# Will this change to a Trainium2 kernel pass its check?

The kernel runs 3 model parts in a row (starcoder3, gmlpb, pe) on the 8 cores of one Trainium2 chip. It is written with Tile and Bass and kept as a source tree under src/, which a build step joins into one file. The check builds it, runs it in the instruction-level simulator with the race detector on, and compares the outputs with a reference. The source before the change passes.

## The change

~~~diff
--- a/src/gmlpb/features.py
+++ b/src/gmlpb/features.py
@@ -30,30 +30,40 @@
             out, bias = m[f"gm_u{i}"][:], k.vec(f"gm_bv{b}", i)[0:size]
             k.over(k.ACT.mark(k.act.activation(out, psum, ACT.Gelu_apprx_tanh, bias=bias, scale=1.0)), 4 + i, f"gm_u{i}")
 def normalize(k, b):
-    m = k.mem
+    m, roots = k.mem, []
     with section(k, f"gm_normalize{b}"):
         mv = m["small"][:, 0 : 2 * TILES].rearrange("p (t s) -> p t s", s=2)
-        for t in range(TILES):
-            done = k.DVE.mark(k.dve.bn_aggr(mv[:, t, :], m[f"gm_allstats{b}"][:, :, t, :]))
-        k.DVE.wait(done)
-        k.DVE.wait(inverse_root(k, mv[:, :, 1]))
-        for t in range(TILES):
-            args = mv[:, t, 0:1], mv[:, t, 1:2], OP.subtract, OP.mult
-            done = k.DVE.mark(k.dve.tensor_scalar(m["gm_n"][:, t, :], m["gm_v"][:, t, :], *args))
-        k.over(done, "gm_n")
+        for half in range(2):
+            tiles = range(2 * half, 2 * half + 2)
+            for t in tiles:
+                done = k.DVE.mark(k.dve.bn_aggr(mv[:, t, :], m[f"gm_allstats{b}"][:, :, t, :]))
+            k.DVE.wait(done)
+            roots.append(inverse_root(k, mv[:, tiles.start : tiles.stop, 1]))
+        for half in range(2):
+            k.DVE.wait(roots[half])
+            for i in range(2):
+                t = 2 * half + i
+                args = mv[:, t, 0:1], mv[:, t, 1:2], OP.subtract, OP.mult
+                done = k.DVE.mark(k.dve.tensor_scalar(m[f"gm_n{half}"][:, i, :], m["gm_v"][:, t, :], *args))
+            k.over(done, f"gm_n{half}")
 def mix(k, b):
     m = k.mem
     with section(k, f"gm_mix{b}"):
-        for i, (first, size) in enumerate(BLOCKS):
-            psum = k.bank(4 + i)[0:size, :]
-            for t in range(TILES):
-                n, w = m["gm_n"][:, t, first : first + size], m[f"gm_wposT{b}"][:, t, :]
-                last = k.pe.matmul(psum, n, w, start=t == 0, stop=t == TILES - 1)
-            k.DVE.wait(k.PE.mark(last))
-            z, c, gain = m[f"gm_z{i}"][:], m[f"gm_c{b}{i}"][:], k.vec(f"gm_gs{b}", i)[0:size]
-            k.over(k.DVE.mark(k.dve.scalar_tensor_tensor(z, psum, gain, c, OP.mult, OP.add)), 4 + i)
-            k.DVE.wait_own()
-            k.over(k.DVE.mark(k.dve.tensor_tensor(z, z, m[f"gm_u{i}"][:], OP.mult)), f"gm_z{i}")
+        for half in range(2):
+            for i, (first, size) in enumerate(BLOCKS):
+                psum = k.bank(4 + i)[0:size, :]
+                for j in range(2):
+                    n, w = m[f"gm_n{half}"][:, j, first : first + size], m[f"gm_wposT{b}"][:, 2 * half + j, :]
+                    last = k.pe.matmul(psum, n, w, start=half + j == 0, stop=half + j == 2)
+                if half:
+                    gate(k, b, i, size, psum, k.PE.mark(last))
+def gate(k, b, i, size, psum, ready):
+    m = k.mem
+    k.DVE.wait(ready)
+    z, c, gain = m[f"gm_z{i}"][:], m[f"gm_c{b}{i}"][:], k.vec(f"gm_gs{b}", i)[0:size]
+    k.over(k.DVE.mark(k.dve.scalar_tensor_tensor(z, psum, gain, c, OP.mult, OP.add)), 4 + i)
+    k.DVE.wait_own()
+    k.over(k.DVE.mark(k.dve.tensor_tensor(z, z, m[f"gm_u{i}"][:], OP.mult)), f"gm_z{i}")
 def parts(k, b, t, banks):
     m, bank = k.mem, banks.take(k.PE)
     psum = k.bank(bank)
--- a/src/gmlpb/plan.py
+++ b/src/gmlpb/plan.py
@@ -25,7 +25,8 @@
     at("gm_h0", [128, KT, 8, ROWS], BF16, low, ("gm_0", "gm_1"))
     at("gm_h1", [128, KT, 8, ROWS], BF16, RD + 25600, ("gm_0", "gm_1"))
     at("gm_v", [128, TILES, OWN], BF16, low + 4096, ("gm_0", "gm_1"))
-    at("gm_n", [128, TILES, OWN], BF16, low + 5632, ("gm_0", "gm_1"))
+    for half in range(2):
+        at(f"gm_n{half}", [128, 2, OWN], BF16, low + 5632 + 768 * half, ("gm_0", "gm_1"))
     at("gm_u0", [128, 512], BF16, low + 7168, ("gm_0", "gm_1"))
     at("gm_u1", [64, 512], BF16, low + 8192, ("gm_0", "gm_1"))
     at("gm_z0", [128, 512], BF16, low + 9216, ("gm_0", "gm_1"))
~~~

## Review

The diff splits gm_n into gm_n0 and gm_n1 and splits normalize and mix by halves. In the changed file src/gmlpb/features.py, what stands around normalize and mix, which imports and constants do they use, and which other functions there touch gm_v, gm_allstats or banks 4 and 5?

~~~text
$ cat -n src/gmlpb/features.py | sed -n '1,80p'
1	from src.common.kern import ACT, OP
2	from src.common.norm_rows import inverse_root
3	from src.common.order import Ring, section
4	from src.common.rows import by_tile, natural
5	from src.gmlpb.config import BLOCKS, KT, OWN, P, TILES
6	def gates(k, b):
7	    m = k.mem
8	    with section(k, f"gm_gates{b}"):
9	        for t in range(TILES):
10	            psum = k.bank(t)[:, 0:OWN]
11	            k.pe.matmul(psum, m["ones"][0:1, :], m[f"gm_bg{b}"][:], start=True, stop=False)
12	            for kt in range(KT):
13	                h = m[f"gm_h{b}"][:, kt, 2 * t : 2 * t + 2, :].rearrange("q c r -> q (c r)")
14	                last = k.pe.matmul(psum, h, m[f"gm_wg{b}"][:, kt, :], start=False, stop=kt == KT - 1)
15	            k.ACT.wait(k.PE.mark(last))
16	            ready = k.ACT.mark(k.act.activation(m["gm_v"][:, t, :], psum, ACT.Gelu_apprx_tanh))
17	            k.over(ready, t)
18	            k.DVE.wait(ready)
19	            done = k.DVE.mark(k.dve.bn_stats(m["gm_stats"][:, t, :], m["gm_v"][:, t, :]))
20	        k.over(done, "gm_stats")
21	def values(k, b):
22	    m = k.mem
23	    with section(k, f"gm_values{b}"):
24	        for i, (first, size) in enumerate(BLOCKS):
25	            psum = k.bank(4 + i)[0:size, :]
26	            for kt in range(KT):
27	                w, h = m[f"gm_wv{b}"][:, kt, first : first + size], natural(m[f"gm_h{b}"][:, kt, :, :], 0, TILES)
28	                last = k.pe.matmul(by_tile(psum), w, h, start=kt == 0, stop=kt == KT - 1)
29	            k.ACT.wait(k.PE.mark(last))
30	            out, bias = m[f"gm_u{i}"][:], k.vec(f"gm_bv{b}", i)[0:size]
31	            k.over(k.ACT.mark(k.act.activation(out, psum, ACT.Gelu_apprx_tanh, bias=bias, scale=1.0)), 4 + i, f"gm_u{i}")
32	def normalize(k, b):
33	    m = k.mem
34	    with section(k, f"gm_normalize{b}"):
35	        mv = m["small"][:, 0 : 2 * TILES].rearrange("p (t s) -> p t s", s=2)
36	        for t in range(TILES):
37	            done = k.DVE.mark(k.dve.bn_aggr(mv[:, t, :], m[f"gm_allstats{b}"][:, :, t, :]))
38	        k.DVE.wait(done)
39	        k.DVE.wait(inverse_root(k, mv[:, :, 1]))
40	        for t in range(TILES):
41	            args = mv[:, t, 0:1], mv[:, t, 1:2], OP.subtract, OP.mult
42	            done = k.DVE.mark(k.dve.tensor_scalar(m["gm_n"][:, t, :], m["gm_v"][:, t, :], *args))
43	        k.over(done, "gm_n")
44	def mix(k, b):
45	    m = k.mem
46	    with section(k, f"gm_mix{b}"):
47	        for i, (first, size) in enumerate(BLOCKS):
48	            psum = k.bank(4 + i)[0:size, :]
49	            for t in range(TILES):
50	                n, w = m["gm_n"][:, t, first : first + size], m[f"gm_wposT{b}"][:, t, :]
51	                last = k.pe.matmul(psum, n, w, start=t == 0, stop=t == TILES - 1)
52	            k.DVE.wait(k.PE.mark(last))
53	            z, c, gain = m[f"gm_z{i}"][:], m[f"gm_c{b}{i}"][:], k.vec(f"gm_gs{b}", i)[0:size]
54	            k.over(k.DVE.mark(k.dve.scalar_tensor_tensor(z, psum, gain, c, OP.mult, OP.add)), 4 + i)
55	            k.DVE.wait_own()
56	            k.over(k.DVE.mark(k.dve.tensor_tensor(z, z, m[f"gm_u{i}"][:], OP.mult)), f"gm_z{i}")
57	def parts(k, b, t, banks):
58	    m, bank = k.mem, banks.take(k.PE)
59	    psum = k.bank(bank)
60	    for i in range(2):
61	        last = k.pe.matmul(psum, m[f"gm_z{i}"][:, P * t : P * t + P], m[f"gm_wout{b}{i}"][:], start=i == 0, stop=i == 1)
62	    line, copy = ((k.ACT, k.act.copy), (k.DVE, k.dve.tensor_copy))[t % 2]
63	    line.wait(k.PE.mark(last))
64	    point = line.mark(copy(m[f"gm_part{t}"][:], psum))
65	    banks.free(point)
66	    k.over(point, f"gm_part{t}")
67	    return point
68	def output(k, b):
69	    with section(k, f"gm_output{b}"):
70	        banks = Ring(range(4))
71	        for t in range(TILES):
72	            parts(k, b, t, banks)
73	        banks.over(k)
~~~

Lines 32 to 56 of features.py show the old normalize and mix: mix itself holds no PE wait on gm_n, and inverse_root comes from src/common/norm_rows.py (line 2). gm_v is read at line 42 and gm_allstats at line 37; gates writes gm_v, values uses banks 4 and 5. What does inverse_root write, on which engine, with which temporaries, and does it wait between its steps when called twice?

~~~text
$ cat -n src/common/norm_rows.py | sed -n '1,50p'
1	from src.common.kern import OP
2	EPS = 1e-5
3	def row_stats(k, x, stats, mv, ready=None, eps=EPS):
4	    dve, (rows, width) = k.DVE, x.shape
5	    n = width // 512
6	    for i in range(n):
7	        dve.wait(ready[i] if ready else None)
8	        dve.mark(k.dve.bn_stats(stats[:rows, i, :], x[:, 512 * i : 512 * i + 512]))
9	    dve.wait_own()
10	    dve.mark(k.dve.bn_aggr(mv[:rows, :], stats[:rows, 0:n, :]))
11	    dve.wait_own()
12	    return inverse_root(k, mv[:rows, 1:2], eps)
13	def inverse_root(k, variance, eps=EPS):
14	    rows, cols = variance.shape
15	    k.POOL.wait(k.DVE.mark(k.dve.tensor_scalar(variance, variance, eps, None, OP.add)))
16	    return k.POOL.mark(k.pool.tensor_tensor(variance, variance, k.mem["minus_half"][:rows, :cols], OP.pow))
17	def center_scale(k, out, x, mv, ready, pieces=1):
18	    k.DVE.wait(ready)
19	    rows, width = x.shape
20	    n = width // pieces
21	    points = []
22	    for i in range(pieces):
23	        cols = slice(n * i, n * i + n)
24	        args = mv[:rows, 0:1], mv[:rows, 1:2], OP.subtract, OP.mult
25	        points.append(k.DVE.mark(k.dve.tensor_scalar(out[:, cols], x[:, cols], *args)))
26	    return points
~~~

Features.py line 3 imports section and Ring from src/common/order.py, and normalize and mix end with k.over calls whose bookkeeping was not shown there. What does section do with tile names such as gm_n0 and gm_n1?

~~~text
$ cat -n src/common/order.py | sed -n '1,60p'
1	from contextlib import contextmanager
2	class Line:
3	    def __init__(self, k, engine, name):
4	        self.k, self.engine, self.count = k, engine, 0
5	        self.sem = k.tc.alloc_semaphore(name)
6	    def mark(self, instruction):
7	        instruction.then_inc(self.sem, 1)
8	        self.count += 1
9	        return self, self.count, self.k.section_id
10	    def wait(self, *points):
11	        for point in points:
12	            if isinstance(point, list):
13	                self.wait(*point)
14	            elif point and point[2] == self.k.section_id:
15	                self.engine.wait_ge(point[0].sem, point[1])
16	    def wait_own(self):
17	        self.engine.wait_ge(self.sem, self.count)
18	class Ring:
19	    def __init__(self, buffers):
20	        self.buffers, self.credit, self.turn, self.at = list(buffers), [None] * len(buffers), 0, 0
21	    def take(self, writer):
22	        self.at = self.turn % len(self.buffers)
23	        self.turn += 1
24	        writer.wait(self.credit[self.at])
25	        return self.buffers[self.at]
26	    def free(self, points, at=None):
27	        self.credit[self.at if at is None else at] = points
28	    def over(self, k):
29	        for name, points in zip(self.buffers, self.credit):
30	            if points:
31	                k.over(points, name)
32	@contextmanager
33	def section(k, name):
34	    k.section_id += 1
35	    for line in k.lines:
36	        line.count = 0
37	    k.touched, k.listed, done = {}, {}, {}
38	    with k.tc.tile_critical(name=name, done=done):
39	        yield
40	        for name, tensor in k.touched.items():
41	            points = k.listed.get(name) or [(line, line.count) for line in k.lines if line.count]
42	            for point in points:
43	                done.setdefault((point[0].sem, point[1]), []).append(tensor[:])
44	        for line in k.lines:
45	            if line.count:
46	                done.setdefault((line.sem, line.count), [])
47	    k.touched = k.listed = None
~~~

norm_rows.py lines 13 to 16 show an in-place DVE add on the variance, a POOL wait on that mark, then a POOL power with no wait after it; order.py lines 40 to 43 hand each touched tensor its listed points, else the counts of the lines. Where in src/ are gm_n, minus_half, small, touched, listed, over and the arena's at set or named?

~~~text
$ grep -rnE 'gm_n\b|"gm_n|minus_half|"small"|\btouched\b|\blisted\b|def over|def at\b|def bank|normalize\(|features\.|[^_]mix\(|startswith' src
src/starcoder3/attend.py:29:        self.att = Attention(k, Ring([0, 1]), weights, turned, Ring([2, 3]), k.mem["small"])
src/starcoder3/ln1.py:9:        small = m["small"]
src/starcoder3/ln1.py:14:        scaled = center_scale(k, n[:], m["sc_x"][:], m["small"][:, 48:50], None, pieces=2)
src/starcoder3/residual.py:12:    x1, stats = m[f"sc_x1{chunk.name}"], m["small"][0:rows, 16 + 6 * j : 22 + 6 * j]
src/starcoder3/residual.py:19:    rows, mv = chunk.rows, k.mem["small"][:, 52:54]
src/starcoder3/residual.py:21:        k.DVE.mark(k.dve.bn_aggr(mv[:rows, :], k.mem["small"][:rows, 16:52].rearrange("p (n s) -> p n s", s=6)))
src/starcoder3/residual.py:25:    x1, n, mv = k.mem[f"sc_x1{chunk.name}"], k.mem[f"sc_n2{chunk.name}"], k.mem["small"][:, 52:54]
src/pe/owned.py:27:    m, small = k.mem, k.mem["small"]
src/pe/enter.py:7:        small = k.mem["small"]
src/pe/enter.py:13:        (ready,) = center_scale(k, m["pe_n"][:], m["gm_y"][0:ROWS, :], m["small"][:, 48:50], None)
src/pe/attend.py:23:    att, banks = Attention(k, Ring([0, 1]), weights, turned, Ring([2, 3]), m["small"]), Ring([5, 6, 7])
src/schedule.py:18:GAPS = {"upA": 0, "low": 3, "gm_norm": 1, "gm_h": 3, "gm_stats": 2, "gm_parts": 2}
src/common/kern.py:15:        self.section_id, self.touched, self.listed = 0, None, None
src/common/kern.py:23:        if self.touched is not None:
src/common/kern.py:24:            self.touched[name] = tensor
src/common/kern.py:25:    def over(self, points, *names):
src/common/kern.py:29:                self.listed[name] = points
src/common/kern.py:33:    def bank(self, i):
src/common/kern.py:36:    def bank16(self, i):
src/common/norm_rows.py:16:    return k.POOL.mark(k.pool.tensor_tensor(variance, variance, k.mem["minus_half"][:rows, :cols], OP.pow))
src/common/order.py:28:    def over(self, k):
src/common/order.py:37:    k.touched, k.listed, done = {}, {}, {}
src/common/order.py:40:        for name, tensor in k.touched.items():
src/common/order.py:41:            points = k.listed.get(name) or [(line, line.count) for line in k.lines if line.count]
src/common/order.py:47:    k.touched = k.listed = None
src/common/setup.py:13:    at("small", [128, 64], F32, offset + 1024, ("start", "end"))
src/common/setup.py:14:    at("minus_half", [128, 8], F32, offset + 1280, ("start", "end"))
src/common/setup.py:20:        k.POOL.mark(k.pool.memset(m["minus_half"][:], -0.5))
src/common/attention.py:52:    def over(self):
src/gmlpb/layer.py:23:    k.rest.fill("gm_norm")
src/gmlpb/layer.py:30:    features.gates(k, b)
src/gmlpb/layer.py:34:    features.values(k, b)
src/gmlpb/layer.py:38:    features.normalize(k, b)
src/gmlpb/layer.py:39:    features.mix(k, b)
src/gmlpb/layer.py:40:    features.output(k, b)
src/gmlpb/rows.py:9:        small = k.mem["small"]
src/gmlpb/rows.py:15:        (ready,) = center_scale(k, m["gm_rows_n"][:], x(), m["small"][0:ROWS, 48:50], None)
src/gmlpb/plan.py:28:    at("gm_n", [128, TILES, OWN], BF16, low + 5632, ("gm_0", "gm_1"))
src/gmlpb/features.py:32:def normalize(k, b):
src/gmlpb/features.py:34:    with section(k, f"gm_normalize{b}"):
(45 lines in all)
~~~

The grep shows small [128, 64] and minus_half [128, 8] in setup.py lines 13 and 14, and touched and listed set by kern.py lines 15 to 29; the list was cut at 40 of 45 lines. From kern.py: what does k.mem mark as touched, does over merge repeated names or overwrite, and how are bank tiles and the engine lines set up?

~~~text
$ cat -n src/common/kern.py | sed -n '1,60p'
1	from concourse import mybir
2	from src.common.arena import Arena
3	from src.common.order import Line
4	BF16, F32 = mybir.dt.bfloat16, mybir.dt.float32
5	OP, ACT = mybir.AluOpType, mybir.ActivationFunctionType
6	AX = mybir.AxisListType
7	CORES = 8
8	EVERYONE = [list(range(CORES))]
9	class Kern:
10	    def __init__(self, tc, ins, outs):
11	        self.tc, self.nc, self.ins, self.outs = tc, tc.nc, ins, outs
12	        nc = tc.nc
13	        self.pe, self.act, self.dve, self.pool, self.sp = nc.tensor, nc.scalar, nc.vector, nc.gpsimd, nc.sync
14	        self.pid = nc.sync.partition_id()
15	        self.section_id, self.touched, self.listed = 0, None, None
16	        self.mem = Arena(nc, self.touch)
17	        self.banks = [nc.alloc_psum_tensor(f"bank{i}", [128, 512], F32) for i in range(8)]
18	        self.ring, self.turn = list(range(8)), 0
19	        engines = (("pe", nc.tensor), ("act", nc.scalar), ("dve", nc.vector), ("pool", nc.gpsimd))
20	        self.lines = [Line(self, engine, name + "_line") for name, engine in engines]
21	        self.PE, self.ACT, self.DVE, self.POOL = self.lines
22	    def touch(self, name, tensor):
23	        if self.touched is not None:
24	            self.touched[name] = tensor
25	    def over(self, points, *names):
26	        points = points if isinstance(points, list) else [points]
27	        if all(point[2] == self.section_id for point in points):
28	            for name in names:
29	                self.listed[name] = points
30	    def affine(self, name, tile):
31	        i = ("g_a", "b_a", "g_m", "b_m").index(name)
32	        return self.mem["sc_affine"][:, i, tile : tile + 1]
33	    def bank(self, i):
34	        self.touch(i, self.banks[i])
35	        return self.banks[i][:]
36	    def bank16(self, i):
37	        return self.bank(i).bitcast(BF16)
38	    def next_bank(self):
39	        self.turn += 1
40	        return self.ring[(self.turn - 1) % len(self.ring)]
~~~

From the diff hunk at src/gmlpb/plan.py: who else lies in bytes low + 5632 to low + 7168, and over which lifetimes?

~~~text
$ cat -n src/gmlpb/plan.py | sed -n '1,60p'
1	from src.common.kern import BF16, F32
2	from src.gmlpb.config import KT, OWN, ROWS, TILES
3	from src.starcoder3.plan import RA, RB, RC, RD, SLOT
4	def place(k, places):
5	    at, end = k.mem.place, places["end"]
6	    for b in range(2):
7	        last = f"gm_{b}"
8	        slot, wide, small = RC + SLOT * b + 1024, RC + SLOT * (2 + b) + 1024, RC + SLOT * 4 + 1024
9	        at(f"gm_wg{b}", [128, KT, OWN], BF16, slot, ("sc_upA", last))
10	        at(f"gm_wv{b}", [128, KT, OWN], BF16, slot + 1536, ("sc_upA", last))
11	        at(f"gm_wout{b}0", [128, 512], BF16, slot + 3072, ("sc_upA", last))
12	        at(f"gm_wout{b}1", [64, 512], BF16, slot + 4096, ("sc_upA", last))
13	        at(f"gm_wposT{b}", [128, TILES, 512], BF16, wide, ("sc_upA", last))
14	        at(f"gm_c{b}1", [64, 512], BF16, wide + 4096, ("sc_upA", last))
15	        at(f"gm_c{b}0", [128, 512], BF16, small + 1024 * b, ("sc_upA", last))
16	        at(f"gm_rowsum{b}", [1, 512], BF16, small + 2048 + 1024 * b, ("sc_upA", "gm_1"))
17	        at(f"gm_wpos{b}", [128, TILES, 512], BF16, RB + SLOT * (3 + b) + 1024, ("sc_upA", "sc_upB"))
18	    for b in range(2):
19	        at(f"gm_bg{b}", [1, OWN], BF16, end + 1024 + 384 * b, ("start", "gm_1"))
20	        at(f"gm_bs{b}", [1, OWN], BF16, end + 1792 + 384 * b, ("start", "gm_1"))
21	        at(f"gm_bo{b}", [ROWS, 512], BF16, places["bias0"] + 1024 * b, ("sc_upA", "gm_1"))
22	        at(f"gm_wperm{b}", [128, TILES, 512], BF16, RB + SLOT * (0 if b == 0 else 2) + 1024, ("sc_upA", "sc_upB"))
23	        at(f"gm_bp{b}", [1, 512], BF16, RB + SLOT * (3 + b) + 5120, ("sc_upA", "sc_upB"))
24	    low, high = RA, RA + 12800
25	    at("gm_h0", [128, KT, 8, ROWS], BF16, low, ("gm_0", "gm_1"))
26	    at("gm_h1", [128, KT, 8, ROWS], BF16, RD + 25600, ("gm_0", "gm_1"))
27	    at("gm_v", [128, TILES, OWN], BF16, low + 4096, ("gm_0", "gm_1"))
28	    at("gm_n", [128, TILES, OWN], BF16, low + 5632, ("gm_0", "gm_1"))
29	    at("gm_u0", [128, 512], BF16, low + 7168, ("gm_0", "gm_1"))
30	    at("gm_u1", [64, 512], BF16, low + 8192, ("gm_0", "gm_1"))
31	    at("gm_z0", [128, 512], BF16, low + 9216, ("gm_0", "gm_1"))
32	    at("gm_z1", [64, 512], BF16, low + 10240, ("gm_0", "gm_1"))
33	    at("gm_stats", [128, TILES, 6], F32, low + 11264, ("gm_0", "gm_1"))
34	    at("gm_allstats0", [128, 8, TILES, 6], F32, low + 11360, ("gm_0", "gm_1"))
35	    at("gm_allstats1", [128, 8, TILES, 6], F32, RD + 33792, ("gm_0", "gm_1"))
36	    at("gm_x", [ROWS, 512], F32, high, ("gm_0", "gm_1"))
37	    at("gm_rows_n", [ROWS, 512], BF16, high + 2048, ("gm_0", "gm_1"))
38	    at("gm_h_own", [128, KT, ROWS], BF16, high + 3072, ("gm_0", "gm_1"))
39	    for t in range(TILES):
40	        at(f"gm_part{t}", [128, 512], BF16, high + 3584 + 1024 * t, ("gm_0", "gm_1"))
41	        at(f"gm_recv0{t}", [128, 512], BF16, high + 7680 + 1024 * t, ("gm_0", "gm_1"))
42	        at(f"gm_recv1{t}", [128, 512], BF16, RD + 29696 + 1024 * t, ("gm_0", "gm_1"))
43	    at("gm_y", [ROWS, 512], BF16, high + 16384, ("gm_1", "end"))
~~~

The grep pointed to layer.py lines 23 to 40 for the call order gates, values, normalize, mix, output. What runs between these calls, and what else on DVE, POOL or the banks 4 and 5 stands between normalize and mix?

~~~text
$ cat -n src/gmlpb/layer.py | sed -n '1,50p'
1	from src.common.exchange import meeting
2	from src.common.order import section
3	from src.common.root import Output
4	from src.common.setup import turn_vectors
5	from src.gmlpb import features, loads, positions, rows
6	from src.gmlpb.config import ROWS, TILES
7	from src.pe import enter
8	from src.pe import layer as pe_layer
9	from src.pe.config import SCALE
10	def vectors(k):
11	    with section(k, "gm_vectors"):
12	        turn_vectors(k, 1, 5, scaled=[("pe_b_q", SCALE)])
13	def weights(k):
14	    for b in range(2):
15	        k.stream.send(loads.w_in(k, b) + loads.w_out(k, b) + [loads.positions(k, b)])
16	    k.stream.send(loads.late_biases(k))
17	def buffers(k, b):
18	    m = k.mem
19	    return [m[f"gm_h{b}"][:], m[f"gm_allstats{b}"][:]] + [m[f"gm_recv{b}{t}"][:] for t in range(TILES)]
20	def block(k, b, x, meet, late):
21	    m = k.mem
22	    rows.stats(k, b, x)
23	    k.rest.fill("gm_norm")
24	    rows.turn(k, b, x)
25	    meet.gather(m[f"gm_h{b}"][:], m["gm_h_own"][:], "R q b t -> S q b R t")
26	    rows.add_bias(k, b, x)
27	    k.rest.fill("gm_h")
28	    if b == 0:
29	        positions.constants(k, 1)
30	    features.gates(k, b)
31	    stats, all_ = m["gm_stats"][:].rearrange("p t s -> p (t s)"), m[f"gm_allstats{b}"][:]
32	    meet.gather(all_.rearrange("p c t s -> p c (t s)"), stats, "R p f -> S p R f")
33	    late()
34	    features.values(k, b)
35	    if b:
36	        enter.tables(k)
37	    k.rest.fill("gm_stats")
38	    features.normalize(k, b)
39	    features.mix(k, b)
40	    features.output(k, b)
41	    for t in range(TILES):
42	        meet.scatter_rows(m[f"gm_recv{b}{t}"][:], m[f"gm_part{t}"][:])
43	    k.rest.fill("gm_parts")
44	def run(k):
45	    m = k.mem
46	    low = Output(k, "y0_low", lambda t: m["sc_y0"][16 * t : 16 * t + 16, :], 512, k.outs[0][:, 0:512], range(5))
47	    outs = buffers(k, 0) + buffers(k, 1) + k.rest.buffers(range(3)) + [low.all[:]]
48	    with meeting(k, outs) as meet:
49	        block(k, 0, lambda: m["sc_y0"][0:ROWS, :], meet, lambda: low.send(meet))
50	        pe_layer.early_loads(k)
~~~

plan.py lines 27 to 29 put gm_v at low + 4096, gm_n at low + 5632 and gm_u0 at low + 7168 with lifetimes gm_0 to gm_1; kern.py lines 25 to 29 overwrite the points per name; layer.py lines 37 to 40 run normalize, mix and output in turn. From kern.py line 16 and plan.py line 5: does Arena refuse overlaps, order reuse by name, or set lifetimes between phases?

~~~text
$ cat -n src/common/arena.py | sed -n '1,60p'
1	import math
2	from concourse import mybir
3	from src.stages import WHEN
4	SLAB = 207 * 1024
5	class Placed:
6	    def __init__(self, name, handle, touch):
7	        self.name, self.handle, self.touch, self.shape = name, handle, touch, handle.shape
8	    def __getitem__(self, key):
9	        self.touch(self.name, self.handle)
10	        return self.handle[key]
11	class Arena:
12	    def __init__(self, nc, touch):
13	        self.nc, self.touch = nc, touch
14	        self.base = -(-nc.sbuf_base // 32) * 32
15	        nc.alloc_sbuf_tensor("arena", [128, SLAB], mybir.dt.uint8)
16	        self.placed, self.tensors = [], {}
17	    def place(self, name, shape, dtype, offset, life):
18	        size, life = math.prod(shape[1:]) * mybir.dt.size(dtype), (WHEN[life[0]], WHEN[life[1]])
19	        assert offset % 32 == 0 and offset + size <= SLAB, (name, offset, size)
20	        for other, at, length, lives in self.placed:
21	            apart = at + length <= offset or offset + size <= at or lives[1] < life[0] or life[1] < lives[0]
22	            assert apart, f"{name} {offset, size, life} meets {other} {at, length, lives}"
23	        self.placed.append((name, offset, size, life))
24	        handle = self.nc.alloc_sbuf_tensor_at(name, list(shape), dtype, offset=self.base + offset)
25	        self.tensors[name] = Placed(name, handle, self.touch)
26	    def __getitem__(self, name):
27	        return self.tensors[name]
~~~

The section entry stays open, since order.py line 38 passes done to tile_critical. Which file and lines in lib/concourse define tile_critical and handle its done map, so that the waits at entry and the release at exit can be read?

~~~text
$ grep -rnE 'tile_critical|\bdone\b' lib/concourse
(library or docs, not printed)
~~~

arena.py lines 17 to 23 assert disjoint placements and allow reuse through lifetimes; the grep pointed to lib/concourse/tile_rust.pyi lines 302 and 849 for tile_critical and its done argument. From order.py line 38: what does the contract say of entry waits, of tensors listed under done, and of points that are not the last on a semaphore?

~~~text
$ cat -n lib/concourse/tile_rust.pyi | sed -n '845,920p'
(library or docs, not printed)
~~~

The stub at tile_rust.pyi lines 845 to 855 gives only the signature, so entry waits and early points under done were not shown. From order.py line 38, and from the POOL power and DVE statistics that now lie in neighbouring bytes of small: what do the docs say on tile_critical with done, race detector granularity, and two open accumulation groups in different PSUM banks?

~~~text
$ grep -rnE 'tile_critical|done=|granularit|race detector|accumulation group|start=True|in place' docs
(library or docs, not printed)
~~~

The grep pointed to docs/trainium-docs/programming-models/02-tile.md lines 118 to 160 for sections with done; detector granularity did not show, and 01-tensor-engine.md line 23 ties start to clearing the written flags. From order.py line 38: at which point do the engines wait for tiles such as gm_n0 and gm_n1, and how do early points and shared semaphores count?

~~~text
$ cat -n docs/trainium-docs/programming-models/02-tile.md | sed -n '118,172p'
(library or docs, not printed)
~~~

02-tile.md, in its part on `done=`, answers the question: Tile makes a body instruction wait for what came before on the tensors that it uses (line 153), listed values count from the section's entry (147), and a wait_ge of the body on a listed semaphore is raised by what that semaphore had counted when the section began (157). The kernel has to list values at which the tiles are finished (168): gm_n0 is listed at DVE 8 (2 bn_aggr, 1 add, 2 bn_aggr, 1 add, 2 tensor_scalar) and gm_n1 at 10.

## Verdict

1. The change splits gm_n into two tiles, pipelines normalize by halves, and interleaves the mix accumulations in banks 4 and 5.
2. Memory: gm_n0 at low + 5632 and gm_n1 at low + 6400 fill the old 1536 bytes before gm_u0 at low + 7168 (plan.py 27-29); arena.py 20-22 asserts disjointness.
3. Normalize: formerly one DVE wait covered every bn_aggr and one the POOL power. Now each half waits for its own DVE mark; POOL waits for the add (norm_rows.py 15), and roots[half] holds POOL 1 or 2 before the tensor_scalar reads. The half 1 statistics and the half 0 power touch different columns of small: 4-7 against 1 and 3. Detector granularity was not read; an overlap is unlikely.
4. Release: over (kern.py 25-29) lists gm_n0 at DVE 8 and gm_n1 at DVE 10, both true values. Tile makes mix's matmuls wait for their tensor (02-tile.md 153).
5. Semaphores: order.py 8-9 counts marks in order; each POOL and DVE wait names a value of one line. Tile adds the entry counts of listed semaphores (157), and order.py 44-46 lists each line that has marks.
6. Mix: start is set at half + j = 0 and stop at 2, so each bank sums four products with matching wposT indices. Gate waits for the PE mark, made in half 1 alone. No matmul waits on gate within the section.
7. The weightiest risk is two open groups; they use separate banks. The simulator's rule was not read, so it stays open, likely harmless.

Forecast: passes.

## The check

~~~text
tile_stack_starcoder3_gmlpb_pe.py: 50 modules, 1787 lines
Relative error of output 0 in the simulator: 5.283e-03
Relative error of output 1 in the simulator: 7.853e-03
Relative error of output 2 in the simulator: 8.303e-03
1 passed
~~~

## What the pass rests on

The check passed, with relative errors of 5.283e-03, 7.853e-03 and 8.303e-03, and it reported no race; it does not show why. From the diff hunk of normalize, the wait on roots[half] is what separates the POOL power from the DVE scalar reads. Does the check fail when half 1 waits for the root of half 0 instead of its own?

In normalize of src/gmlpb/features.py, DVE.wait(roots[half]) orders the POOL power on mv columns 5 and 7 of small before the DVE tensor_scalar reads of the same columns for tiles 2 and 3. With roots[0] in both halves, the wait of half 1 asks for POOL 1, which the power of half 0 meets. POOL 2 is then awaited by nothing in the section before these reads, so DVE may read the variance while POOL still overwrites it in place.

~~~diff
--- a/src/gmlpb/features.py
+++ b/src/gmlpb/features.py
@@ -40,7 +40,7 @@
             k.DVE.wait(done)
             roots.append(inverse_root(k, mv[:, tiles.start : tiles.stop, 1]))
         for half in range(2):
-            k.DVE.wait(roots[half])
+            k.DVE.wait(roots[0])
             for i in range(2):
                 t = 2 * half + i
                 args = mv[:, t, 0:1], mv[:, t, 1:2], OP.subtract, OP.mult
~~~

The race detector likely stops the run with a RaceCondition on small, between the POOL tensor_tensor power of half 1 and a DVE tensor_scalar read in normalize; the build likely goes through.

~~~text
tile_stack_starcoder3_gmlpb_pe.py: 50 modules, 1787 lines
E   concourse.bass_interp.WorkerRaceCondition: Worker process crashed during simulation: 6 (exit code 1), 7 (exit code 1)
E   Worker 6 raised bass_rust.RaceCondition: Single-core race (core 5)
E   READ(timed_kernel/small_106) without proper synchronization with prior op WRITE(timed_kernel/small_106) which is Pool instruction #53, but this READ is only synchronized with Pool instructions through #52.
E   Prior Instruction I-5273 :  PL TensorTensor wait:S[dve_line]>=195 out=[dt.float32@timed_kernel/small_106_set+5:[[64, 128], [2, 2]]] in=[dt.float32@timed_kernel/small_106_set+5:[[64, 128], [2, 2]], dt.float32@timed_kernel/minus_half_107_set:[[8, 128], [1, 2]]] op=AluOpType.pow  update:S[pool_line]++1 layer=timed_kernel
E   Current Instruction I-5278 : DVE TensorScalarPtr wait:S[pool_line]>=40 out=[dt.bfloat16@timed_kernel/gm_n1_249_set:[[384, 128], [1, 192]]] in=[dt.bfloat16@timed_kernel/gm_v_247_set+384:[[768, 128], [1, 192]], dt.float32@timed_kernel/small_106_set+4:[[64, 128], [1, 1]], dt.float32@timed_kernel/small_106_set+5:[[64, 128], [1, 1]]] op0=AluOpType.subtract reverse0=False op1=AluOpType.mult reverse1=False apply_transpose=False is_tensor_scalar_addr=False is_scalar_tensor_tensor=False is_tensor_tensor_scan=False negate_second_output=False  update:S[dve_line]++1 layer=timed_kernel
E   Prior WRITE AP: PhysicalAccessPattern(ap=[[64, 128], [2, 2]], offset=5, dtype=dt.float32, dynamic_ap_info=None, memref='timed_kernel/small_106', memsetref='timed_kernel/small_106_set', shape_register=None, bass_ap=None)
E   Current READ AP: PhysicalAccessPattern(ap=[[64, 128], [1, 1]], offset=5, dtype=dt.float32, dynamic_ap_info=None, memref='timed_kernel/small_106', memsetref='timed_kernel/small_106_set', shape_register=None, bass_ap=None)
E   Shadow view of prior WRITE:1642
E   Shadow view of current READ:572
E   Prior Instruction Traceback:
E     File "test_sim_stack_starcoder3_gmlpb_pe.py", line 1161, in test_tile_stack_starcoder3_gmlpb_pe
E       _rtest()
E     File "test_sim_stack_starcoder3_gmlpb_pe.py", line 867, in test_tile_stack_starcoder3_gmlpb_pe
E       _ret = tile_stack_starcoder3_gmlpb_pe_kernel(tc, ins, outs)
E     File "src/main.py:7, in tile_stack_starcoder3_gmlpb_pe_kernel
E       schedule__run(common_kern__Kern(tc, ins, outs))
E     File "src/schedule.py:17, in schedule__run
E       schedule__program(k)
E     File "src/schedule.py:27, in schedule__program
E       low = gmlpb_layer__run(k)
E     File "src/gmlpb/layer.py:49, in gmlpb_layer__run
E       gmlpb_layer__block(k, 0, lambda: m["sc_y0"][0:gmlpb_config__ROWS, :], meet, lambda: low.send(meet))
E     File "src/gmlpb/layer.py:38, in gmlpb_layer__block
E       gmlpb_features__normalize(k, b)
E     File "src/gmlpb/features.py:41, in gmlpb_features__normalize
E       roots.append(common_norm_rows__inverse_root(k, mv[:, tiles.start : tiles.stop, 1]))
E     File "src/common/norm_rows.py:16, in common_norm_rows__inverse_root
E       return k.POOL.mark(k.pool.tensor_tensor(variance, variance, k.mem["minus_half"][:rows, :cols], common_kern__OP.pow))
E   Current Instruction Traceback:
E     File "test_sim_stack_starcoder3_gmlpb_pe.py", line 1161, in test_tile_stack_starcoder3_gmlpb_pe
E       _rtest()
E     File "test_sim_stack_starcoder3_gmlpb_pe.py", line 867, in test_tile_stack_starcoder3_gmlpb_pe
E       _ret = tile_stack_starcoder3_gmlpb_pe_kernel(tc, ins, outs)
E     File "src/main.py:7, in tile_stack_starcoder3_gmlpb_pe_kernel
E       schedule__run(common_kern__Kern(tc, ins, outs))
E     File "src/schedule.py:17, in schedule__run
E       schedule__program(k)
E     File "src/schedule.py:27, in schedule__program
E       low = gmlpb_layer__run(k)
E     File "src/gmlpb/layer.py:49, in gmlpb_layer__run
...
E     File "src/gmlpb/features.py:47, in gmlpb_features__normalize
E       done = k.DVE.mark(k.dve.tensor_scalar(m[f"gm_n{half}"][:, i, :], m["gm_v"][:, t, :], *args))
E   caused by RuntimeError: in instruction I-5278: OpDebugInfo(OpDebugInfoData { op_name: None, tensorizer_id: None, filename: Some("tile_stack_starcoder3_gmlpb_pe.py"), lineno: Some(590), bass_funcname: Some("gmlpb_features__normalize"), kernel_name: Some("test_tile_stack_starcoder3_gmlpb_pe:timed_kernel"), 
E   (The other workers' errors are in this exception's `raised`, and on stderr.)
1 failed
~~~

## Why

In normalize of src/gmlpb/features.py, inverse_root is called once per half and returns the mark of a POOL power that overwrites that half's variance columns of small in place; DVE waits for roots[half] before the tensor_scalar instructions read them. With these waits the changed kernel passed. With roots[0] in both halves, which alters only the wait of half 1, worker 6 (core 5) raised RaceCondition: the DVE instruction that writes gm_n1 reads small at offset 5 and is synchronized with Pool only through #52, while the power is #53. No run isolates the split of gm_n or the interleaved accumulations in banks 4 and 5.

In these runs normalize held where DVE waited for the mark of the power that wrote the variance columns it read, and failed where it waited only for an earlier power's mark.

Read before the verdict: src/gmlpb/features.py:1-80, src/common/norm_rows.py:1-50, src/common/order.py:1-60, src/common/kern.py:1-60, src/gmlpb/plan.py:1-60, src/gmlpb/layer.py:1-50, src/common/arena.py:1-60, lib/concourse/tile_rust.pyi:845-920, docs/trainium-docs/programming-models/02-tile.md:118-172.
